# Will this change to a Trainium2 kernel pass its check?

The kernel runs 3 model parts in a row (internvit, dcn, santa) on the 8 cores of one Trainium2 chip. It is written with Tile and Bass and kept as a source tree under src/, which a build step joins into one file. The check builds it, runs it in the instruction-level simulator with the race detector on, and compares the outputs with a reference. The source before the change passes.

## The change

~~~diff
--- a/src/common/exchange.py
+++ b/src/common/exchange.py
@@ -1,7 +1,7 @@
 from contextlib import contextmanager
 from concourse import mybir
-from concourse.replica_groups import get_hbm_peer
-from src.common.types import GROUPS
+from concourse.replica_groups import get_cc_xor_peer_info, get_hbm_peer
+from src.common.types import CORES, GROUPS
 class Line:
     def __init__(self, tc, cc):
         self.tc, self.cc, self.used = tc, cc, 0
@@ -20,6 +20,18 @@
             peer = get_hbm_peer(arm.pa)
             self.cc.remote_dma(out, mine, remote_sem=sem, pid=peer.peer_pid, routing_id=peer.peer_routing_id, dma_engine_mask=peer.peer_dma_mask)
         return sem, 16
+    def to_first(self, every, mine):
+        sem = self._sem()
+        route = lambda core, rank, node: get_cc_xor_peer_info(core, rank, node_id_4=node)
+        total = sum(bin(route(r, r, 0).peer_dma_mask).count("1") for r in range(1, CORES))
+        self.tc.nc.sync.dma_start(out=every[:, 0], in_=mine)
+        for arm in self.tc.SwitchCoreId([mybir.EngineType.Pool], n=128):
+            rank = arm.logical % CORES
+            if rank:
+                to = route(arm.logical, rank, arm.node_id_4)
+                self.cc.remote_dma(every[:, rank], mine, remote_sem=sem, pid=to.peer_pid, routing_id=to.peer_routing_id, dma_engine_mask=to.peer_dma_mask)
+            else:
+                self.cc.wait_inc(sem, total, acquire=[every])
     def landed(self, arrival, *tiles):
         self.cc.wait_inc(arrival[0], arrival[1], acquire=list(tiles))
 class Exchange:
--- a/src/schedule.py
+++ b/src/schedule.py
@@ -30,16 +30,18 @@
     s.every0, s.every1, s.every2 = over("every0", [8, 1024], BF16, 7), over("every1", [8, 1024], BF16, 9), over("every2", [8, 512], BF16, 11)
     k.pid, k.spid = k.nc.vector.partition_id(), k.nc.sync.partition_id()
     return v, m, d, s
-def store(k, s):
-    o, dma = k.outs, k.nc.sync.dma_start
-    for half in range(2):
-        dma(out=o[0].rearrange("(h r q) c -> h q r c", h=2, r=8)[half], in_=s.every0[64 * half : 64 * half + 64])
-    for b in range(4):
-        dma(out=o[1].rearrange("(b p) (r c) -> b p r c", p=P, r=8)[b], in_=s.every1[:, :, 256 * b : 256 * b + 256])
-def store_last(k, s):
-    o, dma = k.outs[2], k.nc.sync.dma_start
-    dma(out=o[0:P, :].rearrange("p (r c) -> p r c", r=8), in_=s.every2[:, :, 0:256])
-    dma(out=o[P:192, :].rearrange("p (r c) -> p r c", r=8), in_=s.every2[0:64, :, 256:512])
+def store(k, s, i):
+    o, every = k.outs[i], (s.every0, s.every1, s.every2)[i]
+    rows = lambda out, in_: k.nc.sync.dma_start(out=out, in_=in_, cond=k.spid == 0)
+    if i == 0:
+        for half in range(2):
+            rows(o.rearrange("(h r q) c -> h q r c", h=2, r=8)[half], every[64 * half : 64 * half + 64])
+    elif i == 1:
+        for b in range(4):
+            rows(o.rearrange("(b p) (r c) -> b p r c", p=P, r=8)[b], every[:, :, 256 * b : 256 * b + 256])
+    else:
+        rows(o[0:P, :].rearrange("p (r c) -> p r c", r=8), every[:, :, 0:256])
+        rows(o[P:192, :].rearrange("p (r c) -> p r c", r=8), every[0:64, :, 256:512])
 def arrivals(v, m, d, s):
     return [v.mrall, v.gotA, v.gotB, *(getattr(m, n + h) for n in "hg" for h in "AB"), d.yT, d.x1allA, d.h1allA, d.x1allB, d.h1allB, d.stallA, d.stallB, d.h2allA, d.h2allB, s.st3all, s.yall, s.every0, s.every1, s.got0, s.got1, s.every2]
 def pair(line, out, mine):
@@ -76,16 +78,17 @@
             line.landed(line.gather(t[:], src[:], "R p c -> S p R c"), t[:])
             t, src = getattr(d, "stall" + h), getattr(d, "st" + h)
             line.landed(line.gather(t[:], src[:], "R p b c -> S p R b c"), t[:])
+        line.to_first(s.every0[:], m.y0r[:])
         finish.run(k, d)
         line.landed(line.gather(s.st3all[:], d.st3[:], "R p b c -> S p R b c"), s.st3all[:])
         line.landed(line.gather(s.yall[:], d.y1T[:], "R p m t -> S p R m t"), s.yall[:])
-        line.landed(line.gather(s.every0[:], m.y0r[:], "R p c -> S p R c"), s.every0[:])
-        line.landed(line.gather(s.every1[:], d.y1[:].rearrange("p b c -> p (b c)"), "R p c -> S p R c"), s.every1[:])
+        line.to_first(s.every1[:], d.y1[:].rearrange("p b c -> p (b c)"))
+        store(k, s, 0)
         smlp.run(k, s)
+        store(k, s, 1)
         line.landed(line.swap(s.got0[:], s.part0[:], "R p s t -> s p R t"), s.got0[:])
         line.landed(line.swap(s.got1[:], s.part1[:], "R p s t -> s p R t"), s.got1[:])
-        store(k, s)
         reduce(k, s, d)
-        line.landed(line.gather(s.every2[:], s.y2[:].rearrange("p b c -> p (b c)"), "R p c -> S p R c"), s.every2[:])
-        store_last(k, s)
+        line.to_first(s.every2[:], s.y2[:].rearrange("p b c -> p (b c)"))
+        store(k, s, 2)
 
~~~

## Review

The diff adds Line.to_first beside gather, swap and landed, and calls self._sem, whose body the diff does not print. This read of src/common/exchange.py asks how a semaphore is chosen, how gather counts its arrivals, and what Exchange and the surrounding context do with Line.

~~~text
$ cat -n src/common/exchange.py | sed -n '1,60p'
1	from contextlib import contextmanager
2	from concourse import mybir
3	from concourse.replica_groups import get_hbm_peer
4	from src.common.types import GROUPS
5	class Line:
6	    def __init__(self, tc, cc):
7	        self.tc, self.cc, self.used = tc, cc, 0
8	    def _sem(self):
9	        self.used += 1
10	        return self.cc.sems[self.used - 1]
11	    def gather(self, out, mine, pattern):
12	        sem = self._sem()
13	        return sem, self.cc.remote_dma_broadcast_einops(out, mine, remote_sem=sem, repeat=pattern)
14	    def swap(self, out, mine, pattern):
15	        sem = self._sem()
16	        return sem, self.cc.remote_dma_broadcast_einops(out, mine, remote_sem=sem, rearrange=pattern)
17	    def to_sibling(self, out, mine):
18	        sem = self._sem()
19	        for arm in self.tc.SwitchCoreId([mybir.EngineType.Pool], n=128):
20	            peer = get_hbm_peer(arm.pa)
21	            self.cc.remote_dma(out, mine, remote_sem=sem, pid=peer.peer_pid, routing_id=peer.peer_routing_id, dma_engine_mask=peer.peer_dma_mask)
22	        return sem, 16
23	    def landed(self, arrival, *tiles):
24	        self.cc.wait_inc(arrival[0], arrival[1], acquire=list(tiles))
25	class Exchange:
26	    def __init__(self, k):
27	        self.k = k
28	    @contextmanager
29	    def line(self, n, outs):
30	        with self.k.tc.collective(replica_groups=GROUPS, sems=n, shared_outs=outs) as cc:
31	            yield Line(self.k.tc, cc)
~~~

Line._sem at src/common/exchange.py:8-10 gives each transfer the next entry of cc.sems, so every call has its own semaphore, and line 30 opens the collective with shared_outs and n. The diff changes the program in src/schedule.py, so this read asks what n is, where every0, every1 and every2 live, and what order the steps have.

~~~text
$ cat -n src/schedule.py | sed -n '1,80p'
1	from types import SimpleNamespace
2	from src.common import consts
3	from src.common.params import Pack
4	from src.common.types import BF16, P
5	from src.dcn import config as dcn
6	from src.dcn import cross0, cross1, finish, weights
7	from src.dcn import plan as dplan
8	from src.internvit import config as vit
9	from src.internvit import enter, half_b, ln1
10	from src.internvit import mlp as vmlp
11	from src.internvit import plan as vplan
12	from src.internvit.attend import Attend
13	from src.santa import config as santa
14	from src.santa import mlp as smlp
15	from src.santa import plan as splan
16	from src.santa.down import reduce
17	def setup(k):
18	    sem, ins = k.tc.alloc_semaphore, k.ins
19	    k.sems = SimpleNamespace(x=[sem(f"x{i}") for i in range(4)], own=[sem(f"own{i}") for i in range(2)], w=[sem(f"w{i}") for i in range(3)], early=sem("early"), late=sem("late"), tail=sem("tail"))
20	    consts.make(k)
21	    k.stream.plan(vit.loads(ins) + dcn.loads(ins) + santa.loads(ins))
22	    k.after_up = {1: "sd0", 3: "sd2"}
23	    place = k.arena.place
24	    v, m, d, s = place("vit", vplan.ENTER), place("mlp", vplan.MLP), place("dcn", dplan.PLACES), place("santa", splan.PLACES)
25	    vars(d).update(vars(place("dcn2", dplan.LATER)))
26	    k.early = Pack(k, vit.EARLY, v.pk0, v.cols0, v.cols0b)
27	    k.late = Pack(k, vit.LATE, v.pk1, v.cols1)
28	    k.tail = Pack(k, dcn.COLUMNS + santa.COLUMNS, d.pk2, d.cols2)
29	    over = k.arena.over_ring
30	    s.every0, s.every1, s.every2 = over("every0", [8, 1024], BF16, 7), over("every1", [8, 1024], BF16, 9), over("every2", [8, 512], BF16, 11)
31	    k.pid, k.spid = k.nc.vector.partition_id(), k.nc.sync.partition_id()
32	    return v, m, d, s
33	def store(k, s):
34	    o, dma = k.outs, k.nc.sync.dma_start
35	    for half in range(2):
36	        dma(out=o[0].rearrange("(h r q) c -> h q r c", h=2, r=8)[half], in_=s.every0[64 * half : 64 * half + 64])
37	    for b in range(4):
38	        dma(out=o[1].rearrange("(b p) (r c) -> b p r c", p=P, r=8)[b], in_=s.every1[:, :, 256 * b : 256 * b + 256])
39	def store_last(k, s):
40	    o, dma = k.outs[2], k.nc.sync.dma_start
41	    dma(out=o[0:P, :].rearrange("p (r c) -> p r c", r=8), in_=s.every2[:, :, 0:256])
42	    dma(out=o[P:192, :].rearrange("p (r c) -> p r c", r=8), in_=s.every2[0:64, :, 256:512])
43	def arrivals(v, m, d, s):
44	    return [v.mrall, v.gotA, v.gotB, *(getattr(m, n + h) for n in "hg" for h in "AB"), d.yT, d.x1allA, d.h1allA, d.x1allB, d.h1allB, d.stallA, d.stallB, d.h2allA, d.h2allB, s.st3all, s.yall, s.every0, s.every1, s.got0, s.got1, s.every2]
45	def pair(line, out, mine):
46	    line.landed(line.to_sibling(out, mine), out)
47	def run(k):
48	    v, m, d, s = setup(k)
49	    pp, tiles = k.arena.pp, arrivals(v, m, d, s)
50	    att = Attend(k, v, (pp[0], pp[3]), [pp[2][:, i, :] for i in range(2)], [pp[1][:, i, :] for i in range(2)])
51	    with k.x.line(len(tiles), [t[:] for t in tiles]) as line:
52	        ln1.statistics(k, v)
53	        line.landed(line.gather(v.mrall[:], v.mr[:], "R p c -> S p R c"), v.mrall[:])
54	        enter.run(k, v, att)
55	        line.landed(enter.to_owners(line, v.mixa, v.gotA), v.gotA[:])
56	        half_b.run(k, v, m, att)
57	        line.landed(enter.to_owners(line, v.mixb, v.gotB), v.gotB[:])
58	        pair(line, m.hA[:, 1], m.hA[:, 0])
59	        vmlp.first(k, v, m)
60	        pair(line, m.hB[:, 1], m.hB[:, 0])
61	        pair(line, m.gA[:], m.sA[:])
62	        vmlp.total(k, m, "A")
63	        line.landed(line.gather(d.yT[:], m.y0A[:], "R p k j -> S p R k j"), d.yT[:])
64	        vmlp.second_up(k, m, lambda f: weights.load_rows(k, f, d, (s.bd, santa.N + "b_down")), lambda f: weights.fold(k, f))
65	        cross0.run(k, d)
66	        for h in "AB":
67	            for n in ("x1", "h1"):
68	                t, src = getattr(d, f"{n}all{h}"), getattr(d, ("x1h" if n == "x1" else n) + h)
69	                line.landed(line.gather(t[:], src[:], "R p m c -> S p R m c"), t[:])
70	        vmlp.second_down(k, m)
71	        pair(line, m.gB[:], m.sB[:])
72	        vmlp.total(k, m, "B")
73	        cross1.run(k, d, m)
74	        for h in "AB":
75	            t, src = getattr(d, "h2all" + h), getattr(d, "h2" + h)
76	            line.landed(line.gather(t[:], src[:], "R p c -> S p R c"), t[:])
77	            t, src = getattr(d, "stall" + h), getattr(d, "st" + h)
78	            line.landed(line.gather(t[:], src[:], "R p b c -> S p R b c"), t[:])
79	        finish.run(k, d)
80	        line.landed(line.gather(s.st3all[:], d.st3[:], "R p b c -> S p R b c"), s.st3all[:])
~~~

Lines 29-30 of src/schedule.py place every0, every1 and every2 with k.arena.over_ring at 7, 9 and 11, and line 79 shows finish.run standing where the diff now sends every0 ahead of it. Hazards: every0 over weights still in use, a count that is wrong, outputs stored by one core. This read of the path built from k.arena asks what over_ring shares and what it waits for.

~~~text
$ cat -n src/common/arena.py | sed -n '1,60p'
1	from types import SimpleNamespace
2	from concourse import mybir
3	from src.common.types import BF16, F32, P
4	SLOTS, SLOT_BYTES = 15, 8192
5	CONST_BYTES = 1536
6	RING_AT = 0
7	CONST_AT = RING_AT + SLOTS * SLOT_BYTES
8	WORK_AT = CONST_AT + CONST_BYTES
9	WORK_BYTES = 86 * 1024
10	TOTAL = WORK_AT + WORK_BYTES
11	SIZE = {F32: 4, BF16: 2}
12	class Arena:
13	    def __init__(self, nc, stack):
14	        self.nc = nc
15	        base = -(-nc.sbuf_base // 32) * 32
16	        stack.enter_context(nc.sbuf_tensor("arena", [P, TOTAL + 32], mybir.dt.uint8))
17	        assert base + TOTAL <= nc.sbuf_usable_end
18	        self.base = base
19	        self.ring = [self._at(f"ring{i}", [SLOT_BYTES // 2], BF16, RING_AT + i * SLOT_BYTES) for i in range(SLOTS)]
20	        self.pp = [nc.alloc_psum_tensor(f"pp{i}", [P, 2, 512], F32) for i in range(4)]
21	    def over_ring(self, name, free, dtype, slot):
22	        return self._at(name, free, dtype, RING_AT + slot * SLOT_BYTES)
23	    def _at(self, name, free, dtype, offset):
24	        return self.nc.alloc_sbuf_tensor_at(name, [P, *free], dtype, offset=self.base + offset)
25	    def place(self, layer, places, area=WORK_AT, limit=WORK_BYTES):
26	        out = SimpleNamespace()
27	        for name, (free, dtype, offset) in places.items():
28	            size = SIZE[dtype]
29	            for n in free:
30	                size *= n
31	            assert offset % 32 == 0 and offset + size <= limit, (layer, name, offset, size)
32	            setattr(out, name, self._at(f"{layer}_{name}", free, dtype, area + offset))
33	        return out
~~~

Lines 4 and 21-24 of src/common/arena.py give raw addresses: every0, 8 x 1024 x 2 = 16384 bytes, lies over ring slots 7-8, every1 over 9-10, every2 over 11. This search from k.stream and arena.ring asks how weights take slots, which steps read and release them, and where groups and CORES are defined.

~~~text
$ grep -rnE 'stream\.|\.ring\b|SLOTS|CORES|GROUPS|def (loads|after_up)|after_up|\.y0r|every[012]' src
src/internvit/config.py:13:def loads(ins):
src/internvit/norm2.py:15:        w = [k.stream.view("wo0"), k.stream.view("wo1")]
src/internvit/feed.py:10:        w = [k.stream.view(f"up{g // 2 * 2 + i}") for i in range(2)]
src/internvit/feed.py:26:        w = k.stream.view(f"down{j // 4}")
src/internvit/mlp.py:10:        k.stream.issue(f, "su2", o)
src/internvit/mlp.py:11:        f.finish(o, v.gotB, k.stream.slot("wo0"), k.stream.slot("wo1"))
src/internvit/mlp.py:39:            if g in k.after_up:
src/internvit/mlp.py:40:                k.stream.issue(f, k.after_up[g], up.done[g])
src/internvit/mlp.py:42:        f.finish(up.done[3], m.hB, *(k.stream.slot(f"up{j}") for j in range(4)))
src/internvit/mlp.py:47:        k.stream.issue(f, "sd3", done)
src/internvit/mlp.py:60:    f.finish(done, m.hid, *(k.stream.slot(f"down{j}") for j in range(4)))
src/internvit/enter.py:9:        k.stream.issue(f, "su0")
src/schedule.py:21:    k.stream.plan(vit.loads(ins) + dcn.loads(ins) + santa.loads(ins))
src/schedule.py:22:    k.after_up = {1: "sd0", 3: "sd2"}
src/schedule.py:30:    s.every0, s.every1, s.every2 = over("every0", [8, 1024], BF16, 7), over("every1", [8, 1024], BF16, 9), over("every2", [8, 512], BF16, 11)
src/schedule.py:36:        dma(out=o[0].rearrange("(h r q) c -> h q r c", h=2, r=8)[half], in_=s.every0[64 * half : 64 * half + 64])
src/schedule.py:38:        dma(out=o[1].rearrange("(b p) (r c) -> b p r c", p=P, r=8)[b], in_=s.every1[:, :, 256 * b : 256 * b + 256])
src/schedule.py:41:    dma(out=o[0:P, :].rearrange("p (r c) -> p r c", r=8), in_=s.every2[:, :, 0:256])
src/schedule.py:42:    dma(out=o[P:192, :].rearrange("p (r c) -> p r c", r=8), in_=s.every2[0:64, :, 256:512])
src/schedule.py:44:    return [v.mrall, v.gotA, v.gotB, *(getattr(m, n + h) for n in "hg" for h in "AB"), d.yT, d.x1allA, d.h1allA, d.x1allB, d.h1allB, d.stallA, d.stallB, d.h2allA, d.h2allB, s.st3all, s.yall, s.every0, s.every1, s.got0, s.got1, s.every2]
src/schedule.py:82:        line.landed(line.gather(s.every0[:], m.y0r[:], "R p c -> S p R c"), s.every0[:])
src/schedule.py:83:        line.landed(line.gather(s.every1[:], d.y1[:].rearrange("p b c -> p (b c)"), "R p c -> S p R c"), s.every1[:])
src/schedule.py:89:        line.landed(line.gather(s.every2[:], s.y2[:].rearrange("p b c -> p (b c)"), "R p c -> S p R c"), s.every2[:])
src/dcn/config.py:5:def loads(ins):
src/dcn/cross0.py:18:        wc, wd = k.stream.view("c0"), k.stream.view("d1")
src/dcn/cross0.py:38:        f.finish(z, d.yT, k.stream.slot("c0"), k.stream.slot("d1"))
src/dcn/finish.py:23:        w3 = k.stream.view("d23", 1)
src/dcn/finish.py:49:        f.finish(z, d.h2allA, d.h2allB, k.stream.slot("d23"), k.c.ident)
src/dcn/weights.py:6:        w = k.stream.view(key)
src/dcn/weights.py:7:        k.stream.ready(f.dve, key)
src/dcn/weights.py:9:        f.finish(m, k.stream.slot(key))
src/dcn/cross1.py:11:    f.finish(f.act.tick(nc.scalar.copy(m.y0r[:], turn)), m.y0r, m.y0A, m.y0B, k.arena.pp[3], k.c.ident)
src/dcn/cross1.py:15:        w1, w2 = k.stream.view("c1"), k.stream.view("d23", 0)
src/dcn/cross1.py:50:        f.finish(tm, k.c.identf, k.stream.slot("c1"), k.stream.slot("d23"))
src/common/arena.py:4:SLOTS, SLOT_BYTES = 15, 8192
src/common/arena.py:7:CONST_AT = RING_AT + SLOTS * SLOT_BYTES
src/common/arena.py:19:        self.ring = [self._at(f"ring{i}", [SLOT_BYTES // 2], BF16, RING_AT + i * SLOT_BYTES) for i in range(SLOTS)]
src/common/stream.py:1:from src.common.arena import SLOTS
src/common/stream.py:5:        self.sems = [tc.alloc_semaphore(f"ring_{i}") for i in range(SLOTS)]
src/common/stream.py:12:        return self.arena.ring[self.index[key] % SLOTS]
(49 lines in all)
~~~

The list shows src/dcn/finish.py:23 still reading d23 after the point where every0 is now sent, and src/common/stream.py:12 placing a weight at its index modulo 15. This read of src/common/stream.py asks how index, views and the issue of loads work and what guards a slot when it is reused.

~~~text
$ cat -n src/common/stream.py | sed -n '1,50p'
1	from src.common.arena import SLOTS
2	class Stream:
3	    def __init__(self, tc, arena):
4	        self.arena = arena
5	        self.sems = [tc.alloc_semaphore(f"ring_{i}") for i in range(SLOTS)]
6	        self.loads, self.index, self.next, self.marks = [], {}, 0, {}
7	    def plan(self, loads):
8	        for key, parts in loads:
9	            self.index[key] = len(self.loads)
10	            self.loads.append(parts)
11	    def slot(self, key):
12	        return self.arena.ring[self.index[key] % SLOTS]
13	    def view(self, key, part=0):
14	        at = 0
15	        for i, (_, (a, b)) in enumerate(self.loads[self.index[key]]):
16	            if i == part:
17	                return self.slot(key)[:, at : at + a * b].rearrange("p (a b) -> p a b", a=a)
18	            at += a * b
19	    def issue(self, flow, upto, credit=None):
20	        flow.sp.wait(credit)
21	        while self.next <= self.index[upto]:
22	            key = next(k for k, i in self.index.items() if i == self.next)
23	            sem = self.sems[self.next % SLOTS]
24	            for part, (src, _) in enumerate(self.loads[self.next]):
25	                self.marks[key] = flow.load(flow.sp, sem, self.view(key, part), src)
26	            flow.finish(self.marks[key], self.slot(key))
27	            self.next += 1
28	    def ready(self, lane, key):
29	        lane.wait(self.marks[key])
~~~

The slot of a weight depends on its index in the plan that src/schedule.py:21 joins from three lists called loads. This search in src, from those names, asks for the order of the keys in each list, and how the santa steps name their weights and what issues them.

~~~text
$ grep -rnE 'def loads|return \[|^ +\("|"(su|sd|c|d|up|down|wo|wq|qk)[0-9]|f"(su|sd|up|down|wo|qk|c|d)\{|stream\.(issue|ready|view|slot)|CORES|GROUPS|\bevery|\.(outs)\b' src
src/main.py:14:    for n in ("c0", "c1", "d1", "d2", "d3"):
src/internvit/config.py:13:def loads(ins):
src/internvit/config.py:15:    out = [(f"wo{j}", [(rows("w_o")[:, 4 * j : 4 * j + 4, :], (4, D))]) for j in range(2)]
src/internvit/config.py:16:    out += [(f"up{j}", [(rows("w_up")[:, 4 * (j % 2) : 4 * (j % 2) + 4, D * (j // 2) : D * (j // 2) + D], (4, D))]) for j in range(4)]
src/internvit/config.py:17:    out += [(f"down{j}", [(rows("w_down")[:, 4 * j : 4 * j + 4, :], (4, D))]) for j in range(4)]
src/internvit/norm2.py:15:        w = [k.stream.view("wo0"), k.stream.view("wo1")]
src/internvit/feed.py:10:        w = [k.stream.view(f"up{g // 2 * 2 + i}") for i in range(2)]
src/internvit/feed.py:26:        w = k.stream.view(f"down{j // 4}")
src/internvit/mlp.py:10:        k.stream.issue(f, "su2", o)
src/internvit/mlp.py:11:        f.finish(o, v.gotB, k.stream.slot("wo0"), k.stream.slot("wo1"))
src/internvit/mlp.py:40:                k.stream.issue(f, k.after_up[g], up.done[g])
src/internvit/mlp.py:42:        f.finish(up.done[3], m.hB, *(k.stream.slot(f"up{j}") for j in range(4)))
src/internvit/mlp.py:47:        k.stream.issue(f, "sd3", done)
src/internvit/mlp.py:60:    f.finish(done, m.hid, *(k.stream.slot(f"down{j}") for j in range(4)))
src/internvit/enter.py:9:        k.stream.issue(f, "su0")
src/schedule.py:22:    k.after_up = {1: "sd0", 3: "sd2"}
src/schedule.py:30:    s.every0, s.every1, s.every2 = over("every0", [8, 1024], BF16, 7), over("every1", [8, 1024], BF16, 9), over("every2", [8, 512], BF16, 11)
src/schedule.py:34:    o, dma = k.outs, k.nc.sync.dma_start
src/schedule.py:36:        dma(out=o[0].rearrange("(h r q) c -> h q r c", h=2, r=8)[half], in_=s.every0[64 * half : 64 * half + 64])
src/schedule.py:38:        dma(out=o[1].rearrange("(b p) (r c) -> b p r c", p=P, r=8)[b], in_=s.every1[:, :, 256 * b : 256 * b + 256])
src/schedule.py:40:    o, dma = k.outs[2], k.nc.sync.dma_start
src/schedule.py:41:    dma(out=o[0:P, :].rearrange("p (r c) -> p r c", r=8), in_=s.every2[:, :, 0:256])
src/schedule.py:42:    dma(out=o[P:192, :].rearrange("p (r c) -> p r c", r=8), in_=s.every2[0:64, :, 256:512])
src/schedule.py:44:    return [v.mrall, v.gotA, v.gotB, *(getattr(m, n + h) for n in "hg" for h in "AB"), d.yT, d.x1allA, d.h1allA, d.x1allB, d.h1allB, d.stallA, d.stallB, d.h2allA, d.h2allB, s.st3all, s.yall, s.every0, s.every1, s.got0, s.got1, s.every2]
src/schedule.py:82:        line.landed(line.gather(s.every0[:], m.y0r[:], "R p c -> S p R c"), s.every0[:])
src/schedule.py:83:        line.landed(line.gather(s.every1[:], d.y1[:].rearrange("p b c -> p (b c)"), "R p c -> S p R c"), s.every1[:])
src/schedule.py:89:        line.landed(line.gather(s.every2[:], s.y2[:].rearrange("p b c -> p (b c)"), "R p c -> S p R c"), s.every2[:])
src/dcn/config.py:5:def loads(ins):
src/dcn/config.py:7:    out = [(n, [(rows("w_" + n), (16, 256))]) for n in ("c0", "d1", "c1")]
src/dcn/config.py:8:    return out + [("d23", [(rows("w_d2"), (16, 128)), (rows("w_d3"), (8, 256))])]
src/dcn/cross0.py:18:        wc, wd = k.stream.view("c0"), k.stream.view("d1")
src/dcn/cross0.py:38:        f.finish(z, d.yT, k.stream.slot("c0"), k.stream.slot("d1"))
src/dcn/finish.py:23:        w3 = k.stream.view("d23", 1)
src/dcn/finish.py:49:        f.finish(z, d.h2allA, d.h2allB, k.stream.slot("d23"), k.c.ident)
src/dcn/weights.py:5:    for key in ("c0", "d1"):
src/dcn/weights.py:6:        w = k.stream.view(key)
src/dcn/weights.py:7:        k.stream.ready(f.dve, key)
src/dcn/weights.py:9:        f.finish(m, k.stream.slot(key))
src/dcn/cross1.py:15:        w1, w2 = k.stream.view("c1"), k.stream.view("d23", 0)
src/dcn/cross1.py:50:        f.finish(tm, k.c.identf, k.stream.slot("c1"), k.stream.slot("d23"))
(52 lines in all)
~~~

src/common/stream.py:11-27 and both config files put down1 and down2 (indices 7, 8) under every0, down3 (9) and c0 (10) under every1, d1 (11) under every2; src/internvit/mlp.py:60 and cross0.py:38 release them. The key order of santa's loads was not shown. This search from to_first asks where its library calls are defined.

~~~text
$ grep -rnE 'def (remote_dma|wait_inc|get_cc_xor_peer_info|get_hbm_peer|collective|remote_dma_broadcast_einops|SwitchCoreId|_remote_dma\w*|release_\w+|_peer\w*)\b|peer_dma_mask|shared_outs|num_dma|acquire=' lib/concourse
(library or docs, not printed)
~~~

The search pointed to lib/concourse/replica_groups.py:536-573, for the peer routines, and to lib/concourse/kernels/custom_comms/integration.py:7088, for collective. Before those, the memory question: src/internvit/mlp.py:60 releases down0 to down3. This read asks which step reads down1 and down2, and whether santa's loads, issued up to sd3, can reach slots 7-11.

~~~text
$ cat -n src/internvit/mlp.py | sed -n '20,80p'
20	        b.carry()
21	        nc.scalar.preload_act_table_set(GELU)
22	        for g in range(4):
23	            if g > 1:
24	                up.part(g)
25	            up.gelu(g)
26	        f.finish(up.done[3], m.hA)
27	        f.finish(b.rsm, pp[3], k.c.eps6)
28	        f.finish(b.varied, m.xhB, m.sqB, m.rsB, k.c.ones)
29	        f.finish(b.h, m.rsB, v.xb, m.db)
30	        f.finish(up.out[3], pp[0], pp[1])
31	        share(k, f, m, "A", pp[2], down(k, f, m, pp[2], up.out), b.carried)
32	def second_up(k, m, beside, fold):
33	    with k.flows.section("vit_up_b") as f:
34	        beside(f)
35	        up = Up(k, f, m, "B")
36	        for g in range(4):
37	            up.part(g)
38	            up.gelu(g)
39	            if g in k.after_up:
40	                k.stream.issue(f, k.after_up[g], up.done[g])
41	        fold(f)
42	        f.finish(up.done[3], m.hB, *(k.stream.slot(f"up{j}") for j in range(4)))
43	        f.finish(up.out[3], m.hid, k.arena.pp[0], k.arena.pp[1])
44	def second_down(k, m):
45	    with k.flows.section("vit_down_b") as f:
46	        done = down(k, f, m, k.arena.pp[3], None)
47	        k.stream.issue(f, "sd3", done)
48	        share(k, f, m, "B", k.arena.pp[3], done, None)
49	def share(k, f, m, h, pair, done, carried):
50	    nc = k.nc
51	    out = pair[:].rearrange("p b (m q) -> p (b m) q", m=4)
52	    ls = wide(k.late.block(cfg.N + "ls_m", cfg.KB), cfg.OWN)
53	    c, x2, s = (getattr(m, n + h) for n in ("c", "x2", "s"))
54	    f.dve.wait(done, carried)
55	    f.finish(f.dve.tick(nc.vector.tensor_mul(s[:], out[:, :, 64:128], ls)), s)
56	    t = f.dve.tick(nc.vector.tensor_mul(c[:], out[:, :, 0:64], ls))
57	    f.dve.wait(t)
58	    o = f.dve.tick(nc.vector.tensor_add(c[:], c[:], x2[:]))
59	    f.finish(o, c, x2, pair, k.late.cols)
60	    f.finish(done, m.hid, *(k.stream.slot(f"down{j}") for j in range(4)))
61	def total(k, m, h):
62	    with k.flows.section("vit_total" + h) as f:
63	        c, g, y = (getattr(m, n + h) for n in ("c", "g", "y0"))
64	        f.finish(f.pool.tick(k.nc.gpsimd.tensor_tensor(y[:], c[:], g[:], ALU.add)), c, g, y)
~~~

The lines show the slots of down0 to down3 released at the done that down() returns (its body is not in them), share waiting for done before m.sB is made (54-55), and sd3 issued after done; which slots lie under sd3 was not shown. The next question is count and completion: where in integration.py, found earlier, do remote_dma, wait_inc and the collective's exit sit?

~~~text
$ grep -rnE '^class |^    def (remote_dma|wait_inc|sems|__exit__|remote_dma_broadcast_einops|_track\w*|_check\w*|finish|close|_acquire\w*|_barrier\w*)|remote_sem_inc|expected_inc|wait_inc\(' lib/concourse/kernels/custom_comms/integration.py
(library or docs, not printed)
~~~

The lines of integration.py did not show remote_dma or wait_inc of the object that tc.collective yields; they lie elsewhere. This narrower search over the library asks which file defines them with their shared_outs and their local completion semaphore, so that one read can settle both the tracking of the source and what wait_inc checks.

~~~text
$ grep -rnE 'def (remote_dma|wait_inc|remote_sem_inc|collective|inc_expected|SwitchCoreId)\(|class (Tile\w*Coll\w*|Coll\w*Context|\w*CollectiveContext)|shared_outs:|_shared_outs =|remote_sem_inc\(self' lib/concourse
(library or docs, not printed)
~~~

The search pointed to lib/concourse/tile.py:692-727 for shared_outs and wait_inc and to 1108 for remote_dma of TileCollectiveContext. This read from line 694 on asks what shared_outs means for a remote write, on which engine wait_inc runs, and whether a wait in one SwitchCoreId arm still covers consumers that come after the switch.

~~~text
$ cat -n lib/concourse/tile.py | sed -n '694,773p'
(library or docs, not printed)
~~~

By those library lines, wait_inc on one of the block's own semaphores (not a kept one), without block_collective, executes nothing itself; later accesses to the acquired buffers wait for the arrivals, as do some other instructions, and arms that announce less are padded at the join. So Line.landed itself executes no wait on Pool ahead of every0's send. This read of src/dcn/cross1.py, from line 11 seen earlier, asks what m.y0r and the sends ahead of it take from core 0's second_down.

~~~text
$ cat -n src/dcn/cross1.py | sed -n '1,60p'
1	from src.dcn import config as cfg
2	from src.dcn.cross0 import four, product
3	from src.common.types import ACT, ALU, BF16, P
4	def turn_rows(k, f, m, turn):
5	    nc = k.nc
6	    for i, t in enumerate((m.y0A, m.y0B)):
7	        for j in range(8):
8	            ins = nc.tensor.transpose(turn[64 * i : 64 * i + 64, j * P : (j + 1) * P], t[:, j, :], k.c.ident[:])
9	    t = f.pe.tick(ins)
10	    f.act.wait(t)
11	    f.finish(f.act.tick(nc.scalar.copy(m.y0r[:], turn)), m.y0r, m.y0A, m.y0B, k.arena.pp[3], k.c.ident)
12	def run(k, d, vm):
13	    nc, pp = k.nc, k.arena.pp
14	    with k.flows.section("dcn_cross1") as f:
15	        w1, w2 = k.stream.view("c1"), k.stream.view("d23", 0)
16	        for i, h in enumerate("AB"):
17	            x1, x2, xp, st, h2, x1all, h1all = (getattr(d, n + h) for n in ("x1", "x2", "xp", "st", "h2", "x1all", "h1all"))
18	            z1 = pp[0][:, i, :].rearrange("p (m q) -> p m q", m=2)
19	            z = product(k, f, z1, w1, lambda j: x1all[:, j // 2, j % 2, :], 16)
20	            f.finish(z, x1all)
21	            f.dve.wait(z)
22	            for m in range(2):
23	                t = f.dve.tick(nc.vector.scalar_tensor_tensor(four(x2[:, m, :]), four(z1[:, m, :]), k.tail.col(cfg.N + "b_c1", m), d.own[:, 4 * i : 4 * i + 4, m, :], ALU.add, ALU.mult))
24	            f.dve.wait(t)
25	            xm = f.dve.tick(nc.vector.tensor_add(x2[:], x2[:], x1[:]))
26	            z2 = pp[1][:, i, 0:256]
27	            for j in range(16):
28	                ins = nc.tensor.matmul(z2, w2[:, j, :], h1all[:, j // 2, j % 2, :], start=j == 0, stop=j == 15)
29	            z = f.pe.tick(ins)
30	            f.finish(z, h1all)
31	            f.act.wait(z)
32	            hm = f.act.tick(nc.scalar.activation(h2[:], z2, ACT.Relu, bias=k.tail.col(cfg.N + "b_d2", 0)))
33	            f.finish(hm, h2)
34	            turn = pp[2][:, i, :].rearrange("p (b c) -> p b c", b=2)
35	            f.pe.wait(xm)
36	            for b in range(2):
37	                for m in range(2):
38	                    ins = nc.tensor.transpose(turn[:, b, m * P : (m + 1) * P], x2[:, m, b * P : (b + 1) * P], k.c.identf[:])
39	            tm = f.pe.tick(ins)
40	            f.dve.wait(tm)
41	            for b in range(2):
42	                ins = nc.vector.bn_stats(st[:, b, :], turn[:, b, :])
43	            sm = f.dve.tick(ins)
44	            f.finish(sm, st)
45	            f.act.wait(tm, sm)
46	            pm = f.act.tick(nc.scalar.copy(xp[:], turn))
47	            f.finish(pm, xp, x1, x2)
48	        turn_rows(k, f, vm, pp[3][:, 0, :].bitcast(BF16))
49	        f.finish(pm, pp[0], pp[1], pp[2], d.own, d.cols2)
50	        f.finish(tm, k.c.identf, k.stream.slot("c1"), k.stream.slot("d23"))
~~~

cross1.py:48 makes m.y0r last; turn_rows (5-11) reads m.y0A and m.y0B, and the h2 and st sources come from x1all and h1all, gathered before second_down. Unopened: mask counts and remote_dma's source tracking. What does the check report for the changed kernel?

## Verdict

1. The change sends every0 with to_first before finish.run and the st3all gather, instead of after the st3all and yall gathers (schedule.py:79-82).
2. Memory: arena.py:21-24 gives bare addresses. every0, 8 x 1024 x 2 = 16384 bytes, covers ring slots 7-8 of 8192 bytes. config.py:13-17 and stream.py:7-12 put down1 and down2 (indices 7, 8) there. Core 0 reads them in second_down until done (mlp.py:44-46, 60).
3. Before: the sends followed finish.run, whose reads of h2all (finish.py:49) likely made d.st3 depend on core 0's h2, whose matmuls stand behind second_down on core 0's PE.
4. Now: wait_inc on one of the block's own semaphores (not a kept one), without block_collective, executes nothing itself (lib/concourse/tile.py), so Line.landed adds no wait of its own on Pool. On core r, m.y0r needs y0A and y0B (cross1.py:5-11); the h2 and st sends ahead need x1all and h1all, gathered at schedule.py:66-69, before second_down. gB comes from the sibling alone. Nothing read orders cores 2-7 behind core 0's second_down. This hazard fires: a remote write against core 0's PE reads.
5. every1 (down3, c0) still follows st3all, so it likely keeps its order; every2 is likely unchanged.
6. Count: each call has its own semaphore, and the join pads the other arms (tile.py:756-760). Mask totals, source reuse and stores from core 0 alone stay open, weighed below step 4.

Forecast: data race.

## The check

~~~text
tile_stack_internvit_dcn_santa.py: 32 modules, 1245 lines
E   concourse.bass_interp.WorkerRaceCondition: Worker process crashed during simulation: 1 (exit code 1)
E   Worker 1 raised bass_rust.RaceCondition: Multi-core race on timed_kernel/every0_232: prior op issued by core 0, current op issued by core 3 (detected on core 0)
E   WRITE(timed_kernel/every0_232) without proper synchronization with prior op READ(timed_kernel/ring7_101) which is core 0 PE instruction #973, but this WRITE is only synchronized with core 0 PE instructions through #916.
E   Prior Instruction I-2187 :  PE Matmult out=[dt.float32@pp3_set:[[1024, 128], [1, 128]]] in=[dt.bfloat16@timed_kernel/mlp_hid_171_set+896:[[2048, 128], [1, 128]], dt.bfloat16@timed_kernel/ring7_101_set+3072:[[4096, 128], [1, 128]]] start_tensor_calc=False stop_tensor_calc=False tile_size=(128, 128) tile_position=(0, 0)  layer=timed_kernel
E   Current Instruction I-2586 :  PL RemoteDMAHostgenTriggerAnt wait:S[monotonic_255]>=R[Pool_monotonic_255_cnt] out=[dt.bfloat16@timed_kernel/every0_232_set+3072:[[8192, 128], [1, 1024]]] in=[dt.bfloat16@timed_kernel/mlp_y0r_174_set:[[1024, 128], [1, 1024]]] local_sem_update=SyncUpdate(sync_type='semaphore', id=167, ant_name='DMAHOSTGEN1_88', update_mode='sem-add-imm', update_value=16, update_reg=None) dma_engine_masks=[65535] alu_ops=[0] n_srcs=[1] n_dsts=[1] dst_core_ids=[4] dst_routing_ids=[0] dst_write_sems=[159] dst_write_sem_names=['collective_16_88'] src_core_ids=[256] src_read_sems=[256] src_read_sem_names=['']  layer=timed_kernel
E   Prior READ AP: PhysicalAccessPattern(ap=[[4096, 128], [1, 128]], offset=3072, dtype=dt.bfloat16, dynamic_ap_info=None, memref='timed_kernel/ring7_101', memsetref='timed_kernel/ring7_101_set', shape_register=None, bass_ap=None)
E   Current WRITE AP: PhysicalAccessPattern(ap=[[8192, 128], [1, 1024]], offset=3072, dtype=dt.bfloat16, dynamic_ap_info=None, memref='timed_kernel/every0_232', memsetref='timed_kernel/every0_232_set', shape_register=None, bass_ap=None)
E   Shadow view of prior READ:887
E   Shadow view of current WRITE:1301
E   Prior Instruction Traceback:
E     File "test_sim_stack_internvit_dcn_santa.py", line 1161, in test_tile_stack_internvit_dcn_santa
E       _rtest()
E     File "test_sim_stack_internvit_dcn_santa.py", line 867, in test_tile_stack_internvit_dcn_santa
E       _ret = tile_stack_internvit_dcn_santa_kernel(tc, ins, outs)
E     File "src/main.py:23, in tile_stack_internvit_dcn_santa_kernel
E       schedule__run(k)
E     File "src/schedule.py:72, in schedule__run
E       internvit_mlp__second_down(k, m)
E     File "src/internvit/mlp.py:46, in internvit_mlp__second_down
E       done = internvit_feed__down(k, f, m, k.arena.pp[3], None)
E     File "src/internvit/feed.py:30, in internvit_feed__down
E       ins = nc.tensor.matmul(out[:, i, :], w[:, j % 4, i * common_types__P : (i + 1) * common_types__P], m.hid[:, j, :], start=j == 0 and i % 4 == 0, stop=j == 15, skip_group_check=True)
E   Current Instruction Traceback:
E     File "test_sim_stack_internvit_dcn_santa.py", line 1161, in test_tile_stack_internvit_dcn_santa
E       _rtest()
E     File "test_sim_stack_internvit_dcn_santa.py", line 867, in test_tile_stack_internvit_dcn_santa
E       _ret = tile_stack_internvit_dcn_santa_kernel(tc, ins, outs)
E     File "src/main.py:23, in tile_stack_internvit_dcn_santa_kernel
E       schedule__run(k)
E     File "src/schedule.py:81, in schedule__run
E       line.to_first(s.every0[:], m.y0r[:])
E     File "src/common/exchange.py:32, in to_first
E       self.cc.remote_dma(every[:, rank], mine, remote_sem=sem, pid=to.peer_pid, routing_id=to.peer_routing_id, dma_engine_mask=to.peer_dma_mask)
E     File "concourse/tile.py", line 1128, in remote_dma
1 failed
~~~

## Finding the cause

The check reports a data race: core 3's write of every0 at src/schedule.py:81 follows core 0's PE instructions only through #916, while down() reads ring7 at #973. A later place behind a dependence on core 0's down() would order it. This read of src/dcn/finish.py asks whether d.st3 takes h2all from all eight cores, so that its send orders what follows on Pool.

~~~text
$ cat -n src/dcn/finish.py | sed -n '1,60p'
1	from src.dcn import config as cfg
2	from src.common.types import ACT, ALU, BF16, LOG_EXP, P
3	def normalize(k, f, d, h):
4	    nc = k.nc
5	    xp, stall, mv, rs = (getattr(d, n + h) for n in ("xp", "stall", "mv", "rs"))
6	    for b in range(2):
7	        ins = nc.vector.bn_aggr(mv[:, b, :], stall[:, :, b, :])
8	    m = f.dve.tick(ins)
9	    f.act.wait(m)
10	    m = f.act.tick(nc.scalar.activation(rs[:], mv[:, :, 1], ACT.Ln, bias=k.c.eps5[:]))
11	    f.act.wait(m)
12	    m = f.act.tick(nc.scalar.activation(rs[:], rs[:], ACT.Exp, scale=-0.5))
13	    f.dve.wait(m)
14	    for b in range(2):
15	        ins = nc.vector.tensor_scalar(xp[:, b, :], xp[:, b, :], mv[:, b, 0:1], rs[:, b : b + 1], ALU.subtract, ALU.mult)
16	    f.dve.wait(f.dve.tick(ins))
17	    wide = lambda t: t[:].unsqueeze(1).broadcast_to([P, 2, 256])
18	    f.dve.wait(f.dve.tick(nc.vector.tensor_mul(xp[:], xp[:], wide(d.gn))))
19	    return f.dve.tick(nc.vector.tensor_add(xp[:], xp[:], wide(d.bb)))
20	def run(k, d):
21	    nc, pp = k.nc, k.arena.pp
22	    with k.flows.section("dcn_finish") as f:
23	        w3 = k.stream.view("d23", 1)
24	        nc.scalar.preload_act_table_set(LOG_EXP)
25	        ready = {h: normalize(k, f, d, h) for h in "AB"}
26	        out = {}
27	        for b in range(4):
28	            h, i = "AB"[b // 2], b % 2
29	            h2all, xp = getattr(d, "h2all" + h), getattr(d, "xp" + h)
30	            bank = pp[b // 2][:, i, 0:256]
31	            for j in range(8):
32	                ins = nc.tensor.matmul(bank, h2all[:, j, i * P : (i + 1) * P], w3[:, j, :], start=j == 0, stop=j == 7)
33	            z = f.pe.tick(ins)
34	            f.dve.wait(z, ready[h])
35	            out[b] = f.dve.tick(nc.vector.tensor_add(d.y1[:, b, :], bank, xp[:, i, :]))
36	            if b < 3:
37	                turn = pp[2 + b // 2][:, i, :].bitcast(BF16)[:, 0:256].rearrange("p (m q) -> p m q", m=2)
38	                f.pe.wait(out[b])
39	                for m in range(2):
40	                    ins = nc.tensor.transpose(turn[:, m, :], d.y1[:, b, m * P : (m + 1) * P], k.c.ident[:])
41	                t = f.pe.tick(ins)
42	                f.dve.wait(out[b])
43	                sm = f.dve.tick(nc.vector.bn_stats(d.st3[:, b, :], d.y1[:, b, :]))
44	                f.act.wait(t)
45	                ym = f.act.tick(nc.scalar.copy(d.y1T[:, :, 64 * b : 64 * b + 64], turn[:, :, 1::2]))
46	        f.finish(sm, d.st3)
47	        f.finish(ym, d.y1T, pp[2], pp[3])
48	        f.finish(out[3], d.y1, pp[0], pp[1], d.gn, d.bb, k.c.eps5, *(getattr(d, n + h) for n in ("xp", "stall", "mv", "rs") for h in "AB"))
49	        f.finish(z, d.h2allA, d.h2allB, k.stream.slot("d23"), k.c.ident)
~~~

Lines 29-46 of src/dcn/finish.py show that each d.st3 block waits for matmuls over h2all[:, 0..7], so the st3all send on Pool follows core 0's h2, and thus its down() on PE. A place behind that send orders every0. The mask count was left open: what mask does get_cc_xor_peer_info, at replica_groups.py:551, give each rank?

~~~text
$ cat -n lib/concourse/replica_groups.py | sed -n '528,600p'
(library or docs, not printed)
~~~

replica_groups.py:551-565 routes to core_id ^ xor_bit, so rank r reaches the first core of its group and the total adds the bits of each rank's mask; the message shows 65535 for one. The sources and got tiles remain: at which offsets do the plans put y0r, y1, y2, part and got, and what shares them?

~~~text
$ grep -rnE ': \(\[|\w+=\(\[|dict\(|PLACES|ENTER|LATER|MLP\b' src
src/internvit/plan.py:2:ENTER = {
src/internvit/plan.py:3:    "xs": ([8, 1024], BF16, 0),
src/internvit/plan.py:4:    "xn": ([3, 1024], BF16, 16384),
src/internvit/plan.py:5:    "xnT": ([8, 1024], BF16, 22528),
src/internvit/plan.py:6:    "xl": ([1024], BF16, 16384),
src/internvit/plan.py:7:    "pT": ([4, 512], BF16, 0),
src/internvit/plan.py:8:    "rc": ([2, 512], F32, 4096),
src/internvit/plan.py:9:    "wraw": ([3, 8, 128], BF16, 38912),
src/internvit/plan.py:10:    "ws": ([3, 8, 128], BF16, 45056),
src/internvit/plan.py:11:    "qa": ([2, 1024], BF16, 51200),
src/internvit/plan.py:12:    "ka": ([2, 1024], BF16, 55296),
src/internvit/plan.py:13:    "va": ([2, 8, 128], BF16, 59392),
src/internvit/plan.py:14:    "mixa": ([512], BF16, 63488),
src/internvit/plan.py:15:    "mixb": ([512], BF16, 64512),
src/internvit/plan.py:16:    "gotA": ([8, 64], BF16, 65536),
src/internvit/plan.py:17:    "gotB": ([8, 64], BF16, 66560),
src/internvit/plan.py:18:    "xo": ([1024], BF16, 67584),
src/internvit/plan.py:19:    "xb": ([8, 128], F32, 69632),
src/internvit/plan.py:20:    "pk0": ([128], BF16, 73728),
src/internvit/plan.py:21:    "pk1": ([128], BF16, 73984),
src/internvit/plan.py:22:    "cols0": ([18], F32, 74496),
src/internvit/plan.py:23:    "cols0b": ([18], BF16, 74592),
src/internvit/plan.py:24:    "cols1": ([80], F32, 74656),
src/internvit/plan.py:25:    "vrow": ([128], BF16, 75168),
src/internvit/plan.py:26:    "cqk": ([2], F32, 75424),
src/internvit/plan.py:27:    "cqs": ([1], F32, 75456),
src/internvit/plan.py:28:    "cv": ([128], F32, 75488),
src/internvit/plan.py:29:    "st6": ([2, 6], F32, 76000),
src/internvit/plan.py:30:    "mr": ([2], F32, 76064),
src/internvit/plan.py:31:    "mrall": ([8, 2], F32, 76096),
src/internvit/plan.py:32:    "mneg": ([2, 4, 72], BF16, 76512),
src/internvit/plan.py:34:MLP = {
src/internvit/plan.py:35:    "hA": ([2, 8, 64], BF16, 8192),
src/internvit/plan.py:36:    "xhA": ([8, 64], BF16, 12288),
src/internvit/plan.py:37:    "xhB": ([8, 64], BF16, 13312),
src/internvit/plan.py:38:    "sqA": ([8, 64], BF16, 14336),
src/internvit/plan.py:39:    "sqB": ([8, 64], BF16, 15360),
src/internvit/plan.py:40:    "rsA": ([64], F32, 16384),
src/internvit/plan.py:41:    "rsB": ([64], F32, 16640),
src/internvit/plan.py:42:    "x2A": ([8, 64], F32, 40960),
(119 lines in all)
~~~

The list ended inside src/internvit/plan.py before y0r, y1 and got0, so it did not show those offsets. This narrower search, on tile entries of these names alone, asks at which offsets the plans put the sources of the three sends and the peers' arrival tiles of santa.

~~~text
$ grep -rnE '"(y0r|y1|y1T|y2|st3|st3all|yall|part[01]|got[01]|y0[AB]|h2all[AB]|stall[AB])": \(' src
src/internvit/plan.py:49:    "y0A": ([8, 64], BF16, 59392),
src/internvit/plan.py:50:    "y0B": ([8, 64], BF16, 60416),
src/internvit/plan.py:51:    "y0r": ([1024], BF16, 61440),
src/dcn/plan.py:20:    "stallA": ([8, 2, 6], F32, 76512),
src/dcn/plan.py:21:    "stallB": ([8, 2, 6], F32, 76896),
src/dcn/plan.py:22:    "st3": ([3, 6], F32, 77280),
src/dcn/plan.py:31:    "h2allA": ([8, 256], BF16, 79872),
src/dcn/plan.py:32:    "h2allB": ([8, 256], BF16, 83968),
src/dcn/plan.py:41:    "y1": ([4, 256], BF16, 47104),
src/dcn/plan.py:42:    "y1T": ([2, 192], BF16, 49152),
src/santa/plan.py:3:    "yall": ([8, 2, 192], BF16, 8192),
src/santa/plan.py:4:    "got0": ([8, 192], BF16, 14336),
src/santa/plan.py:5:    "got1": ([8, 192], BF16, 17408),
src/santa/plan.py:6:    "st3all": ([8, 3, 6], F32, 20480),
src/santa/plan.py:13:    "part0": ([8, 192], BF16, 51200),
src/santa/plan.py:14:    "part1": ([8, 192], BF16, 54272),
src/santa/plan.py:15:    "y2": ([2, 256], BF16, 57344),
~~~

The entries put y0r at 61440, y1 at 47104 and y2 at 57344, while got0 starts at 14336 with 3072 bytes and got1 at 17408 with 3072, so these do not meet. The every0 send goes back behind the st3all and yall sends and stays a transfer to one core. Does this order clear the race?

The message names core 3's remote write of every0 from src/schedule.py:81 against core 0's PE read of ring7 in down(), called by second_down at line 46 of src/internvit/mlp.py. every0 lies over ring slots 7-8, which hold down1 and down2. The change moved this send ahead of finish.run. There, m.y0r on core 3 comes from its own y0A and y0B (src/dcn/cross1.py:5-11), and the wait of Line.landed does not itself hold Pool, so core 3 may write while core 0 still runs down(): ordered through PE #916, read at #973. In the old place, the st3all send stood ahead on Pool; d.st3 needs h2all from all eight cores (src/dcn/finish.py:29-43), and core 0's h2 is written by an ACT activation that waits for PE matmuls placed after down() (src/dcn/cross1.py:27-32).

~~~diff
--- a/src/schedule.py
+++ b/src/schedule.py
@@ -78,10 +78,10 @@
             line.landed(line.gather(t[:], src[:], "R p c -> S p R c"), t[:])
             t, src = getattr(d, "stall" + h), getattr(d, "st" + h)
             line.landed(line.gather(t[:], src[:], "R p b c -> S p R b c"), t[:])
-        line.to_first(s.every0[:], m.y0r[:])
         finish.run(k, d)
         line.landed(line.gather(s.st3all[:], d.st3[:], "R p b c -> S p R b c"), s.st3all[:])
         line.landed(line.gather(s.yall[:], d.y1T[:], "R p m t -> S p R m t"), s.yall[:])
+        line.to_first(s.every0[:], m.y0r[:])
         line.to_first(s.every1[:], d.y1[:].rearrange("p b c -> p (b c)"))
         store(k, s, 0)
         smlp.run(k, s)
~~~

The check likely passes: each core's every0 send then follows its st3all send on Pool, which depends on core 0's h2 and so on the end of its down() reads. The transfers to one core and the earlier stores remain. The mask total and the padding of the arms have not yet been exercised to the end of a run.

~~~text
tile_stack_internvit_dcn_santa.py: 32 modules, 1245 lines
Relative error of output 0 in the simulator: 2.823e-03
Relative error of output 1 in the simulator: 4.413e-03
Relative error of output 2 in the simulator: 5.022e-03
1 passed
~~~

The fix was run again with one part left out at a time (lines of the changed kernel):
- src/schedule.py:81: needed; without it: E   IndexError: list index out of range
- src/schedule.py:85: needed; without it: E   concourse.bass_interp.WorkerFailure: Worker process crashed during simulation: 1 (exit code 1)

## Why

In src/schedule.py the change sent every0 ahead of finish.run. every0 covers ring slots 7 and 8, where down1 and down2 lie. On core 3, m.y0r comes from its own y0A and y0B; by lib/concourse/tile.py, wait_inc on a block's own, not kept, semaphore without block_collective executes nothing itself, so Line.landed put no wait of its own on Pool ahead of the send. The first run raised RaceCondition: core 3's write was synchronized with core 0's PE only through #916, while down() read ring7 at #973. With every0 behind the st3all and yall sends, the check passed; d.st3 needs h2all from eight cores, which likely supplies the order, but the runs do not isolate this. In these runs, every0 sent ahead of finish.run raced with core 0's down(), and every0 sent behind st3all and yall passed.

Read before the verdict: src/common/exchange.py:1-60, src/schedule.py:1-80, src/common/arena.py:1-60, src/common/stream.py:1-50, src/internvit/mlp.py:20-80, lib/concourse/tile.py:694-773, src/dcn/cross1.py:1-60.
